# Will this change to a Trainium2 kernel pass its check?

The kernel runs 4 model parts in a row (falcon, t5enc, olmo, t5dec) on the 8 cores of one Trainium2 chip. It is written with Tile and Bass and kept as a source tree under src/, which a build step joins into one file. The check builds it, runs it in the instruction-level simulator with the race detector on, and compares the outputs with a reference. The source before the change passes.

## The change

~~~diff
--- a/src/common/exchange.py
+++ b/src/common/exchange.py
@@ -24,6 +24,7 @@
             )
         )
         self.slots, self.owed, self.groups, self.sent, self.over, self.taken = {}, {}, {}, {}, [], 0
+        self.arrived = {}
     def close(self):
         if self.cc is not None:
             self.settle_all()
@@ -98,9 +99,12 @@
     def arrive(self, name, aps=None, hold=False):
         counts, zones = self.owed.pop(name)
         assert len(set(counts.values())) == 1, (name, counts)
+        self.arrived[name] = zones
         return self.cc.wait_inc(
             self.slot(name), counts[0], acquire=zones if aps is None else aps, block_collective=hold
         )
+    def hold(self, name):
+        self.tc.nc.gpsimd.keepalive_nop([self.tc.nc.gpsimd.lower_ap(ap) for ap in self.arrived[name]])
     def arrive_at(self, rank, name, aps):
         return self.cc.wait_inc(self.slot(name), self.owed[name][0][rank], acquire=aps)
     def forget_owed(self, names):
--- a/src/falcon/down.py
+++ b/src/falcon/down.py
@@ -10,10 +10,10 @@
     sum_base = lambda: k.nc.vector.tensor_tensor(rest[:], k.x2[s][:], k.b_down[:], ALU.add)
     got = k.op(f"down{s}.base", {"dve": (0.6, k.scoped(f"down{s}", sum_base))}, [k.hid_ready[s][0]], 50 + s)
     for i, bank in ((1, "acc"), (2, "s0"), (3, "acc")):
-        k.summed, k.sent = _plan_other(k, s, i, bank)
+        k.summed[s, i], k.sent[s, i] = _plan_other(k, s, i, bank)
         if s < NS - 1:
             add = k.scoped(f"down{s}", lambda i=i: _add(k, s, i, rest[:]))
-            got = k.op(f"down{s}.{i}.add", {"dve": (dve_us(DC), add)}, [k.sent, got], 50 + s)
+            got = k.op(f"down{s}.{i}.add", {"dve": (dve_us(DC), add)}, [k.sent[s, i], got], 50 + s)
     return _plan_own(k, s, got)
 def _add(k, s, i, out):
     return k.nc.vector.tensor_tensor(out, k.rest[s][:], k.recv[s][:, i - 1, :], ALU.add)
@@ -47,7 +47,8 @@
     copied = k.op(f"{tag}.{i}.copy", {"act": (act_us(DC), lambda: None)}, [pe], 9, closes=[pe])
     name, engines, dst = f"part{s}_{i}", ALL_ENGINES if i == 1 else NEAR_ENGINES, k.recv[s][:, i - 1, :]
     return pe, k.exchange(name, to_distance(name, engines, i, part[:], dst), "down", [dst], [copied], 8, 3.0)
-def plan_rows_to_all(k, s, ready, summed, sent):
+def plan_rows_to_all(k, s, ready):
+    behind = (s + 1, 3 if s + 2 < NS else 1)
     nc, tag = k.nc, f"rows{s}"
     turned = Later(lambda: k.tagged("st", (P, DC // P, P), BF16, name="rows_t"))
     def turn():
@@ -66,18 +67,18 @@
         for n in range(2):
             columns_to_all(k.ex, f"sums{s}", landing[n:P:32], k.sum_rows[s][n:P:32, :], group="rows")
         k.ex.arrive(f"sums{s}", [k.landing_sums[s]])
-    t = k.op(f"{tag}.turn", {"pe": (mm_us(P, 4), k.scoped(tag, turn))}, [ready, summed], 49, opens="st")
+    t = k.op(f"{tag}.turn", {"pe": (mm_us(P, 4), k.scoped(tag, turn))}, [ready, k.summed[behind]], 49, opens="st")
     q = k.op(f"{tag}.squares", {"act": (act_us(DC), k.scoped(tag, squares))}, [ready], 8)
     o = k.op(f"{tag}.out", {"dve": (0.7, k.scoped(tag, out))}, [t, q], 5, closes=[t])
-    a = k.send(tag, send, [o, sent], 5, 12.0)
+    a = k.send(tag, send, [o, k.sent[behind]], 5, 12.0)
     b = k.send(f"gather{s}", lambda: _send_rows(k, s), [ready, a], 5, 4.0)
     k.op(f"store{s}", {"sp": (0.5, k.scoped(f"store{s}", lambda: _store_rows(k, s)))}, [b], 60)
 def _place(k, s, rank):
     first = max(r for r in k.natural[s] if r <= rank)
     return k.natural[s][first][:, rank - first, :]
-def _send_rows(k, s):
+def _send_rows(k, s, group="rows"):
     pieces = [(k.final[s][:], lambda rank: _place(k, s, rank))]
-    to_rank0(k.ex, {f"natural{s}": range(1, 8)}, pieces, own=False, lanes=lanes_to_rank0(small=False), group="rows")
+    to_rank0(k.ex, {f"natural{s}": range(1, 8)}, pieces, own=False, lanes=lanes_to_rank0(small=False), group=group)
 def _store_rows(k, s):
     pairs = []
     for first, places in {**k.natural[s], 0: k.final[s][:].unsqueeze(1)}.items():
@@ -88,11 +89,16 @@
                 dst = k.prog.outs[0][rows, :].rearrange("p (c n) -> p c n", n=DC)
                 pairs.append((dst[:, lo % 4 : lo % 4 + hi - lo, :], places[:, lo - first : hi - first, :]))
     store_rows(k.tc, pairs)
+def settle(k):
+    k.ex.settle("down")
+    k.ex.settle("rows")
+    k.ex.hold(f"rows{NS - 2}")
 def last_rows(k):
     s = NS - 1
     for i in (1, 2, 3):
         _add(k, s, i, (k.final[s] if i == 3 else k.rest[s])[:])
-    _send_rows(k, s)
+    k.natural[s][1] = k.tile(f"nat{s}", [P, 7, DC])
+    k.ex.land(k.natural[s][1])
+    _send_rows(k, s, "last")
     _store_rows(k, s)
-    k.ex.settle_all()
 
--- a/src/falcon/plan.py
+++ b/src/falcon/plan.py
@@ -11,8 +11,8 @@
     x=92, xn=100, h=108, w_qkv=124, v=148, ka=153, qa=161, pt=169, mix=181, junk=182,
     w_up2=92, w_up3=108,
     w_down1=124, w_down2=140, recv=156, part=168, rest=181,
-    final0=76, final1=77, final2=78, final3=63,
-    nat0=84, nat1=116, nat2=79, nat2_6=123, nat2_7=180, nat3=56,
+    final0=76, final1=77, final2=78, final3=132,
+    nat0=84, nat1=116, nat2=79, nat2_6=123, nat2_7=180, nat3=125,
 )
 BANKS = dict(acc=(0, 1), s0=(2,), s1=(3,), st=(4,), pv=(6, 7))
 def plan():
--- a/src/falcon/stages.py
+++ b/src/falcon/stages.py
@@ -56,19 +56,19 @@
         k.nc.gpsimd.memset(cols[:], 0.0)
     k.landing_sums, k.rest = landing_sums(), {}
     k.xT = [k.tile(f"xT{s}", [P, 8, DC], key="rows", plus=s * 8 * KB) for s in range(NS - 1)]
-    places = {"nat0": (0, 1, 7), "nat1": (1, 1, 7), "nat2": (2, 1, 5), "nat2_6": (2, 6, 1), "nat2_7": (2, 7, 1), "nat3": (3, 1, 7)}
+    places = {"nat0": (0, 1, 7), "nat1": (1, 1, 7), "nat2": (2, 1, 5), "nat2_6": (2, 6, 1), "nat2_7": (2, 7, 1)}
     k.natural = [{} for _ in range(NS)]
     for name, (s, first, n) in places.items():
         k.natural[s][first] = k.tile(name, [P, n, DC])
     k.recv = [k.tile(f"recv{s}", [P, 3, DC], key="recv", plus=s * 3 * KB) for s in range(NS)]
-    k.ex.open(24, [*k.recv, *k.xT, *k.landing_sums, *(t for slot in k.natural for t in slot.values())])
-    behind_slot, ready = guest(k, k.up_read[NS - 1][3]), {}
+    k.ex.open(25, [*k.recv, *k.xT, *k.landing_sums, *(t for slot in k.natural for t in slot.values())])
+    behind_slot, ready, k.summed, k.sent = guest(k, k.up_read[NS - 1][3]), {}, {}, {}
     for s in range(NS):
         ready[s] = plan_down(k, s)
         if s < NS - 1:
             behind_slot(s, ready[s])
         if s:
-            plan_rows_to_all(k, s - 1, ready[s - 1], k.summed, k.sent)
+            plan_rows_to_all(k, s - 1, ready[s - 1])
     k.planner.run()
     tiles = (k.xT[i // 2][:, block(i % 2, 4), :] for i in range(6))
     k.prog.next_x = NextX([t.rearrange("p c (b t) -> p (c b) t", t=P) for t in tiles], sums=k.landing_sums)
--- a/src/schedule.py
+++ b/src/schedule.py
@@ -9,7 +9,7 @@
 STAGES = (
     ("falcon", falcon.up_to_hidden),
     ("falcon", falcon.down_and_rows, ("t5enc", t5enc.plan_early), ("t5enc", t5enc.landing_sums)),
-    ("t5enc", t5enc.start, ("falcon", falcon_down.last_rows)),
+    ("t5enc", t5enc.start, ("falcon", falcon_down.settle), ("falcon", falcon_down.last_rows)),
     ("t5enc", t5enc.attention),
     ("t5enc", t5enc.hidden, ("olmo", olmo.load_half), ("t5dec", t5dec.load_source)),
     ("olmo", olmo.early),
--- a/src/t5enc/plan.py
+++ b/src/t5enc/plan.py
@@ -70,7 +70,7 @@
     return gain
 def weight(e, which, k, cols):
     return e.w_k[k // 8][:, k % 8, cols] if which == "w_k" else {"w_q": e.w_q, "w_v": e.w_v}[which][:, k, cols]
-def load_bias(e):
+def rest_loads(e):
     ins = e.ins
     strip = lambda h: bass.AP(ins["pos_bias"], h * NB, [[1, P], [1, STRIP]])
     loads = e.filled_parts("strip", HEADS, [P, STRIP], strip, "strips")
@@ -78,16 +78,15 @@
     e.g_m = e.tile("g_m", [P, 2])
     with e.nc.allow_non_contiguous_dma(reason="256 gains, 2 per partition"):
         e.stream.load([*loads, Load(e.g_m, ins["g_m"][:].rearrange("(m p) -> p m", p=P))])
-def rest_loads(e):
-    ins = e.ins
-    rows = ins["w_o"][:, :].rearrange("(r p j) n -> p r j n", p=P, j=2)
-    loads = [e.filled("w_o", [P, KD, CW], rows, lambda t: t[:].rearrange("p (r j) n -> p r j n", j=2))]
     halves = lambda key, k, n, name: e.filled_parts(
         key, 2, [P, k, n], lambda half: by_blocks(ins[name][block(half, k * P), :]), key
     )
     w_g, w_u, w_d = halves("w_g", 8, FC, "w_gate"), halves("w_u", 8, FC, "w_up"), halves("w_d", 4 * NF, CW, "w_down")
-    e.stream.load([*loads, w_g[0], w_u[0], w_g[1], w_u[1], *w_d])
-    e.w_o = loads[0].tile
+    rows = ins["w_o"][:, :].rearrange("(r p j) n -> p r j n", p=P, j=2)
+    w_o = e.filled("w_o", [P, KD, CW], rows, lambda t: t[:].rearrange("p (r j) n -> p r j n", j=2))
+    for part in ([*w_g, *w_u], [w_o], w_d):
+        e.stream.load(part)
+    e.w_o = w_o.tile
     e.w_g, e.w_u, e.w_d = ([one.tile for one in w] for w in (w_g, w_u, w_d))
 def early_tiles(e):
     t = lambda name, shape, dtype=BF16: e.tile(name, [P, *shape], dtype)
--- a/src/t5enc/stages.py
+++ b/src/t5enc/stages.py
@@ -9,7 +9,7 @@
 from src.t5enc.ffn import down, ffn_unit, ffn_up, send_hid, send_out, store_out
 from src.t5enc.oproj import ffn_columns, ffn_row, ffn_row_on_pool, ffn_stats, project_o, send_xy
 from src.t5enc.plan import (
-    RINGS, attention_tiles, early_tiles, ffn_tiles, load_bias, plan, plan_first_loads, rest_loads, start_tiles,
+    RINGS, attention_tiles, early_tiles, ffn_tiles, plan, plan_first_loads, rest_loads, start_tiles,
 )
 from src.t5enc.qkv import project_qk, project_v, row_broadcast, row_stats
 class Encoder(Layer):
@@ -39,16 +39,17 @@
     e.const.make("ones")
     nc.gpsimd.memset(e.ssq[3][:], 0.0)
     zero_one(nc, e.flip[:], [([[1, P]], 1 - P, 1)])
-def start(e, last_rows):
+def start(e, settle, last_rows):
     e.nc.scalar.preload_act_table_set("natural_log_exp_and_others")
     e.ring = e.banks(RINGS["start"])
     start_tiles(e)
-    load_bias(e)
+    settle()
+    rest_loads(e)
     run(START, start_steps(e))
-    last_rows()
-    rest_loads(e)
     for i in range(NT):
         own_blocks(e.nc.gpsimd, e.xres[:, :, block(i)], e.xT[i], e.prog.pid(e.nc.gpsimd))
+    last_rows()
+    e.nc.gpsimd.memset(e.tile("over_rows", [P, 8, NF * P], key="hid_all1")[0:1, 0, 0:1], 0.0)
 def attention(e):
     attention_tiles(e)
     e.ex.open(24, [*e.mix, *e.ssq, e.own])
~~~

## Review

The change moves final3 and nat3, splits the settling of falcon's exchanges into a new step, and reorders encoder loads. What do the slots, owed counts, land and open functions of src/common/exchange.py do with semaphores and arrivals?

~~~text
$ cat -n src/common/exchange.py | sed -n '1,80p'
1	from contextlib import ExitStack
2	import concourse.bass as bass
3	from concourse import mybir
4	from src.common.config import CHIP, ENG, N_CORES
5	from src.common.routes import ARMS, address, mask_of, rank_of
6	BY_SENDER = dict(repeat="R p f -> S p R f")
7	ROWS = dict(repeat="R p f -> S (R p) f")
8	SPREAD = dict(repeat="R (i j) f -> S (R i) (j f)", sizes={"i": 16, "j": 8})
9	TOKENS = dict(rearrange="R (S t) c -> S (t R) c")
10	TOKENS_STACKED = dict(rearrange="R (S t) c -> S (R t) c")
11	OWN_SENDS = "own sends"
12	class Group:
13	    def __init__(self, slot):
14	        self.slot, self.due, self.sources = slot, dict.fromkeys(range(N_CORES), 0), {r: [] for r in range(N_CORES)}
15	class Exchange:
16	    def __init__(self, tc):
17	        self.tc, self.cc = tc, None
18	    def open(self, slots, landing, alternate=False):
19	        self.close()
20	        self.landing, self.block = [t[:] for t in landing], ExitStack()
21	        self.cc = self.block.enter_context(
22	            self.tc.collective(
23	                replica_groups=CHIP, sems=slots, shared_outs=self.landing, alternate_barrier_sems=alternate
24	            )
25	        )
26	        self.slots, self.owed, self.groups, self.sent, self.over, self.taken = {}, {}, {}, {}, [], 0
27	    def close(self):
28	        if self.cc is not None:
29	            self.settle_all()
30	            assert self.taken == len(self.cc.sems) and not self.owed, (self.taken, list(self.owed))
31	            self.block.close()
32	            self.cc = None
33	    def land(self, *tiles):
34	        self.landing.extend(t[:] for t in tiles)
35	    def slot(self, name):
36	        if name not in self.slots:
37	            if self.over and name[0] != "settled":
38	                self.slots[name] = self.over.pop(0)
39	            else:
40	                assert self.taken < len(self.cc.sems), f"{name}: the block has {self.taken} semaphores"
41	                self.slots[name], self.taken = self.cc.sems[self.taken], self.taken + 1
42	        return self.slots[name]
43	    def reuse(self, *names):
44	        self.over += [self.slots[name] for name in names]
45	    def _group(self, name):
46	        if name not in self.groups:
47	            self.groups[name] = Group(self.slot(("settled", name)))
48	        return self.groups[name]
49	    def _owe(self, name, rank, count, aps):
50	        counts, zones = self.owed.setdefault(name, (dict.fromkeys(range(N_CORES), 0), []))
51	        counts[rank] += count
52	        zones.extend(ap for ap in aps if not any(ap is one for one in zones))
53	    def broadcast(self, name, dst, src, pattern, group=None):
54	        one = group and self._group(group)
55	        count = self.cc.remote_dma_broadcast_einops(
56	            dst, src, remote_sem=self.slot(name), local_sem=one.slot if one else None, **pattern
57	        )
58	        trigger = self.cc.last_trigger.ins
59	        self.sent.setdefault(name, []).append(trigger)
60	        self.tc.add_to_no_dep_group(OWN_SENDS, trigger)
61	        for rank in range(N_CORES):
62	            self._owe(name, rank, count, [dst])
63	            if one:
64	                one.due[rank] += self.tc.nc.gpsimd.remote_dma_broadcast_local_sem_inc
65	                one.sources[rank].append(src)
66	    def send(self, plan, group=None, then=None, engines=(ENG.Pool,), forget=False):
67	        one, seen = group and self._group(group), set()
68	        steps = {rank: plan(rank) for rank in range(N_CORES)}
69	        for rank, sends in steps.items():
70	            for name, moves in sends:
71	                self.slot(name)
72	                for lanes, _, dsts in moves:
73	                    for to, dst in dsts:
74	                        self._owe(name, to, len(lanes), [dst])
75	        for arm in self.tc.SwitchCoreId(list(engines), n=ARMS):
76	            rank = rank_of(arm)
77	            for name, moves in steps[rank]:
78	                transfers, taken = [], 0
79	                for lanes, src, dsts in moves:
80	                    mask = mask_of(lanes)
~~~

Lines 28 to 32 require that the semaphores taken equal those opened and that nothing is owed at close; lines 35 to 42 draw the slots. How do settle, settle_all, arrive and forget_owed end these, and what does each wait acquire?

~~~text
$ cat -n src/common/exchange.py | sed -n '80,159p'
80	                    mask = mask_of(lanes)
81	                    assert not mask & taken, (name, rank, lanes)
82	                    taken |= mask
83	                    to = []
84	                    for core, dst in dsts:
85	                        rid, pnc = address(arm, core, mask)
86	                        to.append(bass.Dst(dst, rid=rid, pnc=pnc, write_sem=self.slot(name).sem))
87	                    transfers.append(bass.RemoteDMATransfer(dma_engine_mask=mask, srcs=[src], dsts=to))
88	                    if one and rank not in seen:
89	                        one.sources[rank].append(src)
90	                sent = self.cc.remote_dma_fused(transfers, local_sem=one.slot if one else None)
91	                if forget:
92	                    self.tc.declare_no_dep(sent.ins, group=OWN_SENDS, reason="no bytes in common with them")
93	                if one and rank not in seen:
94	                    one.due[rank] += taken.bit_count()
95	            seen.add(rank)
96	            if then:
97	                then(rank)
98	    def arrive(self, name, aps=None, hold=False):
99	        counts, zones = self.owed.pop(name)
100	        assert len(set(counts.values())) == 1, (name, counts)
101	        return self.cc.wait_inc(
102	            self.slot(name), counts[0], acquire=zones if aps is None else aps, block_collective=hold
103	        )
104	    def arrive_at(self, rank, name, aps):
105	        return self.cc.wait_inc(self.slot(name), self.owed[name][0][rank], acquire=aps)
106	    def forget_owed(self, names):
107	        for name in names:
108	            self.owed.pop(name, None)
109	    def exchange(self, name, dst, src, pattern, group=None):
110	        self.broadcast(name, dst, src, pattern, group)
111	        return self.arrive(name)
112	    def settle(self, name):
113	        group = self.groups[name]
114	        due, group.due = group.due, dict.fromkeys(range(N_CORES), 0)
115	        sources, group.sources = group.sources, {r: [] for r in range(N_CORES)}
116	        if len(set(due.values())) == 1:
117	            every = []
118	            for ap in (ap for r in range(N_CORES) for ap in sources[r]):
119	                if not any(ap is one for one in every):
120	                    every.append(ap)
121	            self._settled(group, due[0], every)
122	        elif any(due.values()):
123	            for arm in self.tc.SwitchCoreId([ENG.Pool], n=ARMS):
124	                self._settled(group, due[rank_of(arm)], sources[rank_of(arm)])
125	    def _settled(self, group, count, sources):
126	        if count:
127	            self.cc.wait_inc(group.slot, count, acquire_for_writing=sources, block_collective=True)
128	    def settle_all(self, but=()):
129	        for name in self.groups:
130	            if name not in but:
131	                self.settle(name)
132	    def forget(self, name, inst):
133	        for trigger in self.sent[name]:
134	            every = mybir.DependencyQuery.ANY_SYNC
135	            self.tc.declare_no_dep(inst.ins, trigger, query=every, reason="the arrivals cover this core's own block")
136	        return inst
137	    def forget_all(self, inst):
138	        self.tc.declare_no_dep(inst.ins, group=OWN_SENDS, reason="the arrivals cover this core's own block")
139	        return inst
~~~

Lines 33 and 34 show that land extends the landing list after the block opens, and line 43 shows a pool of reused slots. Which exchanges, groups and waits does the unchanged src/falcon/down.py plan?

~~~text
$ cat -n src/falcon/down.py | sed -n '1,80p'
1	from src.common.config import ALU, BF16, F32, KB, P, block
2	from src.common.handover import columns_to_all, store_rows, to_rank0
3	from src.common.norms import in_two, square_sums
4	from src.common.pe import accumulate, transposes
5	from src.common.planner import Later, act_us, dve_us, mm_us
6	from src.common.routes import ALL_ENGINES, NEAR_ENGINES, lanes_to_rank0, to_distance
7	from src.falcon.config import DC, KF, NS
8	def plan_down(k, s):
9	    rest = k.rest[s] = k.tile(f"rest{s}", [P, DC], F32, key="rest", plus=s * 2 * KB)
10	    sum_base = lambda: k.nc.vector.tensor_tensor(rest[:], k.x2[s][:], k.b_down[:], ALU.add)
11	    got = k.op(f"down{s}.base", {"dve": (0.6, k.scoped(f"down{s}", sum_base))}, [k.hid_ready[s][0]], 50 + s)
12	    for i, bank in ((1, "acc"), (2, "s0"), (3, "acc")):
13	        k.summed, k.sent = _plan_other(k, s, i, bank)
14	        if s < NS - 1:
15	            add = k.scoped(f"down{s}", lambda i=i: _add(k, s, i, rest[:]))
16	            got = k.op(f"down{s}.{i}.add", {"dve": (dve_us(DC), add)}, [k.sent, got], 50 + s)
17	    return _plan_own(k, s, got)
18	def _add(k, s, i, out):
19	    return k.nc.vector.tensor_tensor(out, k.rest[s][:], k.recv[s][:, i - 1, :], ALU.add)
20	def _matmuls(k, s, i, acc, f0, count):
21	    pairs = ((k.hid[s][:, f, :], k.w_down[i][f // 4][:, f % 4, :]) for f in range(f0, f0 + count))
22	    return accumulate(k.nc, acc.opened()[:], pairs, start=f0 == 0, stop=f0 + count == KF)
23	def _plan_own(k, s, got):
24	    tag, bank = f"down{s}", "s1"
25	    acc = Later(lambda: k.tagged(bank, (P, DC), name="down"))
26	    steps = []
27	    for f0 in range(0, KF, 4):
28	        needs = [k.hid_ready[s][f0 // 4], k.ready_down[0][f0 // 4]]
29	        steps.append((f0, mm_us(DC, 4), lambda f0=f0: _matmuls(k, s, 0, acc, f0, 4), needs))
30	    first, prev = k.chain(f"{tag}.0", tag, bank, steps, 50 + s)
31	    out = (k.final[s] if s < NS - 1 else k.rest[s])[:]
32	    final = lambda: k.nc.vector.tensor_tensor(out, acc[:], k.rest[s][:], ALU.add)
33	    return k.op(f"{tag}.final", {"dve": (0.1 + dve_us(DC), k.scoped(tag, final))}, [prev, got], 5, closes=[first])
34	def _plan_other(k, s, i, bank):
35	    tag = f"down{s}"
36	    acc = Later(lambda: k.tagged(bank, (P, DC), name="down"))
37	    part = k.tile(f"part{s}_{i}", [P, DC], key="part", plus=(3 * s + i - 1) * DC * 2)
38	    def section():
39	        acc.open()
40	        done = {("act", 1): [part, acc[:]], ("pe", 1): [k.hid[s], *k.w_down[i]]}
41	        with k.relay.section(f"{tag}_{i}", done) as relay:
42	            relay.step("pe", _matmuls(k, s, i, acc, 0, KF))
43	            relay.wait(k.nc.scalar, "pe", 1)
44	            relay.step("act", k.nc.scalar.copy(part[:], acc[:]))
45	    deps = [*k.hid_ready[s], *k.ready_down[i]]
46	    pe = k.op(f"{tag}.{i}", {"pe": (mm_us(DC, KF), k.scoped(tag, section))}, deps, 50 + s, opens=bank)
47	    copied = k.op(f"{tag}.{i}.copy", {"act": (act_us(DC), lambda: None)}, [pe], 9, closes=[pe])
48	    name, engines, dst = f"part{s}_{i}", ALL_ENGINES if i == 1 else NEAR_ENGINES, k.recv[s][:, i - 1, :]
49	    return pe, k.exchange(name, to_distance(name, engines, i, part[:], dst), "down", [dst], [copied], 8, 3.0)
50	def plan_rows_to_all(k, s, ready, summed, sent):
51	    nc, tag = k.nc, f"rows{s}"
52	    turned = Later(lambda: k.tagged("st", (P, DC // P, P), BF16, name="rows_t"))
53	    def turn():
54	        t = turned.open()
55	        transposes(nc, ((t[:, b, :], k.final[s][:, block(b)]) for b in range(DC // P)), k.const.ident[:])
56	    def squares():
57	        square_sums(nc, k.turned[s][:], k.final[s][:], k.sums[s][:])
58	    def out():
59	        nc.vector.tensor_copy(k.turned[s][:].rearrange("p (b t) -> p b t", t=P), turned[:])
60	        in_two(nc.vector, k.sum_cols[s][:, 0:2], k.sums[s][:])
61	        nc.vector.transpose(k.sum_rows[s][:], k.sum_cols[s][:])
62	    def send():
63	        columns_to_all(k.ex, tag, k.xT[s][:], k.turned[s][:], group="rows")
64	        k.ex.arrive(tag)
65	        landing = k.landing_sums[s].rearrange("p (r c) -> p r c", r=8)
66	        for n in range(2):
67	            columns_to_all(k.ex, f"sums{s}", landing[n:P:32], k.sum_rows[s][n:P:32, :], group="rows")
68	        k.ex.arrive(f"sums{s}", [k.landing_sums[s]])
69	    t = k.op(f"{tag}.turn", {"pe": (mm_us(P, 4), k.scoped(tag, turn))}, [ready, summed], 49, opens="st")
70	    q = k.op(f"{tag}.squares", {"act": (act_us(DC), k.scoped(tag, squares))}, [ready], 8)
71	    o = k.op(f"{tag}.out", {"dve": (0.7, k.scoped(tag, out))}, [t, q], 5, closes=[t])
72	    a = k.send(tag, send, [o, sent], 5, 12.0)
73	    b = k.send(f"gather{s}", lambda: _send_rows(k, s), [ready, a], 5, 4.0)
74	    k.op(f"store{s}", {"sp": (0.5, k.scoped(f"store{s}", lambda: _store_rows(k, s)))}, [b], 60)
75	def _place(k, s, rank):
76	    first = max(r for r in k.natural[s] if r <= rank)
77	    return k.natural[s][first][:, rank - first, :]
78	def _send_rows(k, s):
79	    pieces = [(k.final[s][:], lambda rank: _place(k, s, rank))]
80	    to_rank0(k.ex, {f"natural{s}": range(1, 8)}, pieces, own=False, lanes=lanes_to_rank0(small=False), group="rows")
~~~

The patch moves final3 to 132 and nat3 to 125 in src/falcon/plan.py. Which other tiles are placed at those offsets in that file, and in what unit?

~~~text
$ cat -n src/falcon/plan.py | sed -n '1,80p'
1	from src.common.arena import X_AT, Plan
2	from src.common.config import KB
3	SBUF = dict(
4	    w_up0=0, w_up1=16,
5	    x_late=0,
6	    h_in=16,
7	    w_o=32, mix_in=48,
8	    h2=64,
9	    x2=80,
10	    mix_src=88,
11	    x=92, xn=100, h=108, w_qkv=124, v=148, ka=153, qa=161, pt=169, mix=181, junk=182,
12	    w_up2=92, w_up3=108,
13	    w_down1=124, w_down2=140, recv=156, part=168, rest=181,
14	    final0=76, final1=77, final2=78, final3=63,
15	    nat0=84, nat1=116, nat2=79, nat2_6=123, nat2_7=180, nat3=56,
16	)
17	BANKS = dict(acc=(0, 1), s0=(2,), s1=(3,), st=(4,), pv=(6, 7))
18	def plan():
19	    fixed = {name: at * KB for name, at in SBUF.items()}
20	    fixed["rows"] = X_AT["t5enc"]
21	    for s in range(3):
22	        fixed |= {f"sum_cols{s}": 91 * KB + 64 * s, f"sum_rows{s}": 91 * KB + 256 + 64 * s, f"sums{s}": 91 * KB + 512 + 32 * s}
23	    return Plan(fixed, [(189 * KB, 204 * KB)])
~~~

The patch makes nat3 a tile created in last_rows and opens 25 slots in place of 24. How does src/falcon/stages.py create the tiles and open the exchange?

~~~text
$ cat -n src/falcon/stages.py | sed -n '1,80p'
1	from src.common.config import F32, KB, KD, P, block
2	from src.common.handover import NextX
3	from src.common.planner import Planned
4	from src.falcon.attention import plan_attention, plan_exchange_mix
5	from src.falcon.config import DC, NB, NS
6	from src.falcon.down import plan_down, plan_rows_to_all
7	from src.falcon.mlp import plan_load_w_down, plan_load_w_up, plan_up
8	from src.falcon.oproj import plan_ln2, plan_loads_o, plan_o_proj
9	from src.falcon.plan import BANKS, plan
10	from src.falcon.qkv import plan_ln1_qkv
11	from src.falcon.start import plan_constants, plan_zero_scores
12	class Falcon(Planned):
13	    def __init__(self, prog):
14	        super().__init__(prog, "falcon", plan(), BANKS)
15	def up_to_hidden(k):
16	    k.w_up, k.ready_up, k.w_down, k.ready_down = {}, {}, {}, {}
17	    k.hid, k.hid_ready, k.up_read = {}, {}, {}
18	    k.h_mid = k.tile("h_mid", [P, 8, KD // 4 * P], key="h", plus=8 * KB)
19	    k.h_in = k.tile("h_in", [P, 8, KD // 2 * P])
20	    k.mix_in = [k.tile(f"mix_in{s}", [P, 8, 2, P], key="mix_in", plus=s * 4 * KB) for s in range(NS)]
21	    k.h2 = [k.tile(f"h2_{s}", [P, 4, 4, P], key="h2", plus=s * 4 * KB) for s in range(NS)]
22	    k.st2 = [k.tile(f"st2_{s}", [P, 4, 6], F32) for s in range(NS)]
23	    k.ex.open(18, [k.h_mid, k.h_in, *k.mix_in, *k.h2, *k.st2])
24	    plan_constants(k)
25	    plan_zero_scores(k)
26	    plan_ln1_qkv(k)
27	    plan_loads_o(k)
28	    k.junk = [(k.tile(f"junk{n}", [P, 512], key="junk", plus=n * KB), None) for n in range(2)]
29	    mix_src = [k.tile(f"mix_src{s}", [P, 2, 2, P], key="mix_src", plus=s * KB) for s in range(NS)]
30	    mixed = [plan_attention(k, j, mix_src[j // 2]) for j in range(NB)]
31	    sent = [plan_exchange_mix(k, s, mix_src[s], mixed[2 * s : 2 * s + 2]) for s in range(NS)]
32	    stats = [plan_o_proj(k, s, sent[s]) for s in range(NS)]
33	    k.h2_in = [plan_ln2(k, s, stats[s]) for s in range(NS)]
34	    qkv = lambda b: [k.k_done[b], k.q_done[b], k.v_done[b], k.v_done[b + 1]]
35	    plan_load_w_up(k, 0, k.x_read, 1.3, pace=k.k_done[4])
36	    plan_load_w_up(k, 2, [*k.x2_ready, k.x_done[1]], 1.4, pace=k.k_done[4])
37	    plan_load_w_up(k, 3, qkv(0) + qkv(2), 1.5, pace=k.k_done[4])
38	    plan_load_w_up(k, 1, qkv(4) + qkv(6), 1.6)
39	    for s in range(NS):
40	        after = [k.last_exp]
41	        if s:
42	            after.append(k.settle(f"settle_h2_{s - 1}", "h2", k.h2_in[s - 1], 8.0, 8.5))
43	        plan_up(k, s, [k.h2_in[s], k.o_done[2]], after)
44	    plan_load_w_down(k, 1, qkv(6), 1.7, pace=k.hid_ready[1][1])
45	    plan_load_w_down(k, 2, mixed, 1.8)
46	    plan_load_w_down(k, 3, k.up_read[3][0:1], 1.9)
47	    plan_load_w_down(k, 0, k.up_read[3][1:2], 2.0)
48	    k.planner.run()
49	    k.ex.settle_all()
50	def down_and_rows(k, guest, landing_sums):
51	    k.final = [k.tile(f"final{s}", [P, DC]) for s in range(NS)]
52	    k.turned = [k.tile(f"turned{s}", [P, DC]) for s in range(NS - 1)]
53	    k.sums = [k.tile(f"sums{s}", [P, 1], F32) for s in range(NS - 1)]
54	    k.sum_cols, k.sum_rows = ([k.tile(f"sum_{name}{s}", [P, 32]) for s in range(NS - 1)] for name in ("cols", "rows"))
55	    for cols in k.sum_cols:
56	        k.nc.gpsimd.memset(cols[:], 0.0)
57	    k.landing_sums, k.rest = landing_sums(), {}
58	    k.xT = [k.tile(f"xT{s}", [P, 8, DC], key="rows", plus=s * 8 * KB) for s in range(NS - 1)]
59	    places = {"nat0": (0, 1, 7), "nat1": (1, 1, 7), "nat2": (2, 1, 5), "nat2_6": (2, 6, 1), "nat2_7": (2, 7, 1), "nat3": (3, 1, 7)}
60	    k.natural = [{} for _ in range(NS)]
61	    for name, (s, first, n) in places.items():
62	        k.natural[s][first] = k.tile(name, [P, n, DC])
63	    k.recv = [k.tile(f"recv{s}", [P, 3, DC], key="recv", plus=s * 3 * KB) for s in range(NS)]
64	    k.ex.open(24, [*k.recv, *k.xT, *k.landing_sums, *(t for slot in k.natural for t in slot.values())])
65	    behind_slot, ready = guest(k, k.up_read[NS - 1][3]), {}
66	    for s in range(NS):
67	        ready[s] = plan_down(k, s)
68	        if s < NS - 1:
69	            behind_slot(s, ready[s])
70	        if s:
71	            plan_rows_to_all(k, s - 1, ready[s - 1], k.summed, k.sent)
72	    k.planner.run()
73	    tiles = (k.xT[i // 2][:, block(i % 2, 4), :] for i in range(6))
74	    k.prog.next_x = NextX([t.rearrange("p c (b t) -> p (c b) t", t=P) for t in tiles], sums=k.landing_sums)
~~~

The patch joins the two load functions of the encoder and adds a tile with key hid_all1. Where does src/t5enc/plan.py place the encoder's tiles?

~~~text
$ cat -n src/t5enc/plan.py | sed -n '1,80p'
1	from concourse import bass
2	from src.common.arena import X_AT, Plan
3	from src.common.config import ALU, BF16, CW, D, F32, KB, KD, P, block
4	from src.common.planner import Later, dve_us
5	from src.common.stream import Load, by_blocks
6	from src.t5enc.config import (
7	    DH, FC, HEADS, NB, NF, NT, N_HID, N_NEXT, N_PB, N_PT, N_SEND, N_SN, N_XY, SSQ_GROUPS, STRIP, T,
8	)
9	SBUF = dict(
10	    w_g=0,
11	    strips=20,
12	    w_u=56,
13	    w_o=76, qt=84, kt=87,
14	    w_k=92, w_q=100, w_v=108,
15	    w_d=164,
16	)
17	MIX = 92 * KB
18	HID = (116 * KB, 126 * KB, 92 * KB, 102 * KB)
19	XYRAW = 136 * KB
20	SSQ = 189 * KB + 1344
21	SN = X_AT["olmo"]
22	PB = SN + N_SN * T * 4
23	PT = PB + N_PB * T * 2
24	BANKS = dict(pt=(0, 1), o=2, s=(4, 6))
25	RINGS = dict(start=(5, 2, 4, 3, 0, 1, 6, 7), attention=(3,), hand_over=(4, 5, 6, 7, 3), ffn=range(8))
26	def plan():
27	    fixed = {name: at * KB for name, at in SBUF.items()}
28	    for i in range(6):
29	        fixed |= {f"xy{i}": X_AT["t5enc"] + 4 * KB * i, f"mix{i}": MIX + 4 * KB * i, f"rows{i}": SN + 4 * KB * i}
30	        fixed[f"hid_all{i}"] = HID[i % N_HID]
31	    fixed |= {f"sn{n}": SN + T * 4 * n for n in range(N_SN)}
32	    fixed |= {f"pb{n}": PB + T * 2 * n for n in range(N_PB)}
33	    fixed |= {f"pt{n}": PT + T * 2 * n for n in range(N_PT)}
34	    fixed["xyraw"] = XYRAW
35	    at = 20 * KB
36	    for names, size in (
37	        (("gu0", "gu1", "gu2"), 4 * P), (("gl0", "gl1", "gl2"), 2 * P), (("rb2_0", "rb2_1"), 4 * P),
38	        (("hid0", "hid1", "hid2"), 10 * P), (("sst0", "sst1"), 512),
39	        ([f"outp{n}" for n in range(NT)], 2 * CW),
40	    ):
41	        for name in names:
42	            fixed[name], at = at, at + size
43	    fixed |= {"g_a": 204 * KB, "g_rows": 205 * KB - 256 - 128, "own": X_AT["olmo own"]}
44	    fixed |= {f"ssq_in{n}": SSQ + 512 * n for n in range(3)}
45	    fixed |= {"sumc0": 124 * KB, "sumc1": 124 * KB + 512, "g_m": 139 * KB}
46	    rest = [(204 * KB + 32, 204 * KB + 896 - 256), (184 * KB, 187 * KB), (90 * KB, 92 * KB)]
47	    return Plan(fixed, [(189 * KB, SSQ), (SSQ + 2 * KB, 204 * KB), *rest], BANKS)
48	def plan_first_loads(e, host, after):
49	    nc, rows = e.nc, e.tile("g_rows", [KD, P])
50	    halves = e.filled_parts("w_k", 2, [P, 8, CW], lambda n: by_blocks(e.ins["w_k"][block(n, D // 2), :]), "w_k")
51	    w_q, w_v = (e.filled(name, [P, KD, CW], by_blocks(e.ins[name])) for name in ("w_q", "w_v"))
52	    e.w_k, e.w_q, e.w_v, e.g_a = [one.tile for one in halves], w_q.tile, w_v.tile, e.tile("g_a", [P, KD])
53	    emit = lambda: e.stream.soft(rows[:], e.ins["g_a"][:].rearrange("(k p) -> k p", p=P))
54	    loaded = host.op("t5enc.g_rows", {"pool": (1.0, emit)}, [after], 54, lag=16.0)
55	    turned = Later(lambda: host.tagged("st", (P, KD), BF16, name="gains_t"))
56	    turn = lambda: nc.tensor.transpose(turned.open()[:], rows[:], e.const.ident[0:KD, 0:KD])
57	    t = host.op("t5enc.turn_gains", {"pe": (0.1, turn)}, [loaded], 49, opens="st")
58	    copy = lambda: nc.vector.tensor_copy(e.g_a[:], turned[:])
59	    gains = host.op("t5enc.gains", {"dve": (0.1, copy)}, [t], 5, closes=[t])
60	    def gained(w, k, lo, n):
61	        by = e.g_a[:, k : k + n].unsqueeze(2).broadcast_to([P, n, CW])
62	        return lambda: nc.vector.tensor_tensor(w[:, lo : lo + n, :], w[:, lo : lo + n, :], by, ALU.mult)
63	    weights = ((("w_k", 0.5, halves[0], 0), ("w_k", 0.5, halves[1], 8)), (("w_q", 1.0, w_q, 0), ("w_v", 1.0, w_v, 0)))
64	    ready = {(n, k): host.load(f"t5enc.{n}{k}", size, [one], [after], prio=55) for n, size, one, k in sum(weights, ())}
65	    def gain(slot, behind):
66	        for n, _, one, k in weights[slot - 1] if slot else ():
67	            for lo in range(0, one.tile.shape[1], 2):
68	                ways = {"dve": (dve_us(2 * CW), gained(one.tile, k + lo, lo, 2))}
69	                host.op(f"t5enc.{n}{k + lo}.gained", ways, [ready[n, k], gains, behind], 95)
70	    return gain
71	def weight(e, which, k, cols):
72	    return e.w_k[k // 8][:, k % 8, cols] if which == "w_k" else {"w_q": e.w_q, "w_v": e.w_v}[which][:, k, cols]
73	def load_bias(e):
74	    ins = e.ins
75	    strip = lambda h: bass.AP(ins["pos_bias"], h * NB, [[1, P], [1, STRIP]])
76	    loads = e.filled_parts("strip", HEADS, [P, STRIP], strip, "strips")
77	    e.bias = [one.tile for one in loads]
78	    e.g_m = e.tile("g_m", [P, 2])
79	    with e.nc.allow_non_contiguous_dma(reason="256 gains, 2 per partition"):
80	        e.stream.load([*loads, Load(e.g_m, ins["g_m"][:].rearrange("(m p) -> p m", p=P))])
~~~

The patch's last sends go through to_rank0 with the new group last. How does src/common/handover.py wait for them, and what does store_rows do at rank 0?

~~~text
$ cat -n src/common/handover.py | sed -n '1,80p'
1	import concourse.bass as bass
2	from src.common.config import CW, ENG, P
3	from src.common.exchange import BY_SENDER, SPREAD, TOKENS
4	from src.common.routes import ARMS, rank_of, reach
5	class NextX:
6	    def __init__(self, rows, own=None, sums=None):
7	        self.rows, self.own, self.sums, self.behind = rows, own, sums, None
8	def columns_to_all(ex, name, x, src, group=None):
9	    ex.broadcast(name, x, src, BY_SENDER, group)
10	def tokens_to_all(ex, name, x, src, group=None):
11	    ex.broadcast(name, x, src, SPREAD, group)
12	def own_tokens(ex, name, own, src, group=None):
13	    ex.exchange(name, own, src, TOKENS, group)
14	def own_columns(engine, out, x, pid):
15	    engine.tensor_copy(out, x[:, bass.ds(pid * CW, CW)])
16	def own_blocks(engine, out, x, pid):
17	    pairs = x.rearrange("p (r m) t -> p r m t", m=CW // P)
18	    engine.tensor_copy(out.unsqueeze(1), pairs[:, bass.ds(pid, 1), :, :])
19	def on_rank0(tc, engine, emit):
20	    for arm in tc.SwitchCoreId([engine], n=ARMS):
21	        if rank_of(arm) == 0:
22	            emit()
23	def _store(tc, pairs, **how):
24	    for out, rows in pairs:
25	        tc.nc.sync.dma_start(out=out, in_=rows, **how)
26	def store_rows(tc, pairs, **how):
27	    on_rank0(tc, ENG.SP, lambda: _store(tc, pairs, **how))
28	def to_rank0(ex, sets, pieces, *, own=True, lanes=reach, wait=True, group=None, stores=None):
29	    name_of = {rank: name for name, ranks in sets.items() for rank in ranks}
30	    def plan(rank):
31	        if rank == 0 and not own or rank not in name_of:
32	            return []
33	        return [(name_of[rank], [(lanes(rank, 0), src, [(0, dst(rank))])]) for src, dst in pieces]
34	    def then(rank):
35	        if rank != 0 or not wait:
36	            return
37	        for name, ranks in sets.items():
38	            if name is not None:
39	                ex.arrive_at(0, name, [dst(r) for r in ranks for _, dst in pieces])
40	            if stores:
41	                _store(ex.tc, stores(ranks))
42	    ex.send(plan, group, then, (ENG.Pool, ENG.SP) if stores else (ENG.Pool,))
43	    if wait:
44	        ex.forget_owed(sets)
~~~

src/falcon/stages.py line 51 still creates final3 at the start of down_and_rows, now at 132 KB where the table puts w_down1 from 124 to 140 KB. Where does plan_load_w_down in src/falcon/mlp.py put the four w_down weights, and with which keys?

~~~text
$ cat -n src/falcon/mlp.py | sed -n '1,75p'
1	from concourse import bass
2	from src.common.config import ACTF, KB, KD, P, block
3	from src.common.pe import project_T
4	from src.common.planner import Later, mm_us
5	from src.common.routes import xor_index
6	from src.common.stream import by_blocks
7	from src.falcon.config import DC, KF
8	from src.falcon.start import column
9	def _plan_parts(k, key, shape, src, name, deps, prio, pace):
10	    loads = k.filled_parts(f"{name}_", 4, shape, lambda part: lambda: by_blocks(src(part)), key)
11	    ops = [k.load(f"{name}.{part}", 0.5, [one], deps, prio=prio, pace=pace) for part, one in enumerate(loads)]
12	    return [one.tile for one in loads], ops
13	def plan_load_w_up(k, q, deps, prio, pace=None):
14	    def rows(i):
15	        row = xor_index(k.prog.pid(k.nc.sync) % 4, i) * DC
16	        return k.ins["w_up"][bass.ds(row, DC), q * 512 : (q + 1) * 512]
17	    k.w_up[q], k.ready_up[q] = _plan_parts(k, f"w_up{q}", [P, 4, 512], rows, f"w_up{q}", deps, prio, pace)
18	def plan_load_w_down(k, i, deps, prio, pace=None):
19	    def columns(part):
20	        column = xor_index(k.prog.pid(k.nc.sync) % 4, i) * DC
21	        return k.ins["w_down"][part * 4 * P : (part + 1) * 4 * P, bass.ds(column, DC)]
22	    key = ("w_up1", "w_down1", "w_down2", "w_up0")[i]
23	    k.w_down[i], k.ready_down[i] = _plan_parts(k, key, [P, 4, DC], columns, f"w_down{i}", deps, prio, pace)
24	def plan_up(k, s, arrived, after):
25	    nc, tag = k.nc, f"up{s}"
26	    over = {} if s == 0 else dict(key="h2", plus=(s - 1) * 4 * KB)
27	    hid = k.tile(f"hid{s}", [P, KF, P], **over)
28	    k.hid[s], k.hid_ready[s], k.up_read[s] = hid, [], []
29	    for q in range(4):
30	        acc, steps = Later(lambda: k.tagged("acc", (P, 4, P), name="up")), []
31	        for f in range(4):
32	            def pe(q=q, f=f, acc=acc):
33	                weight = lambda d, f: k.w_up[q][d // 4][:, d % 4, block(f)]
34	                project_T(nc, lambda f: acc.opened()[:, f, :], weight, lambda d: k.h2[s][:, d // 4, d % 4, :], [f])
35	            steps.append((f"{q}.{f}", mm_us(P, KD), pe, [*arrived, *k.ready_up[q]]))
36	        first, prev = k.chain(tag, tag, "acc", steps, 40 + s)
37	        k.up_read[s].append(prev)
38	        def act(q=q, acc=acc):
39	            for f in range(4):
40	                last = nc.scalar.activation(
41	                    hid[:, 4 * q + f, :], acc[:, f, :], ACTF.Gelu_apprx_tanh, bias=column(k, "b_up", 4 * q + f)
42	                )
43	            return last
44	        deps = [prev, k.ready_vec["b_up"], *after]
45	        k.hid_ready[s].append(k.op(f"{tag}.{q}.gelu", {"act": (1.1, k.scoped(tag, act))}, deps, 6, closes=[first]))
~~~

In mlp.py line 22 the key w_down1 holds weight 1. HID places hid_all1 at 126 KB while nat3 goes to 125 and final3 to 132. What are T and FF in src/t5enc/config.py?

~~~text
$ cat -n src/t5enc/config.py | sed -n '1,30p'
1	from src.common.config import ALL8, N_CORES, P
2	T, FF = 768, 5120
3	NT = T // P
4	HEADS, DH = 4, 64
5	FC = FF // N_CORES
6	NF = FC // P
7	RMS_EPS = 1e-6
8	NB = 2 * T - 1
9	STRIP = T + (NT - 1) * P
10	N_SN, N_PB, N_PT = 2, 4, 8
11	N_XY = 3
12	N_HID = 4
13	N_SEND = 3
14	SSQ_GROUPS = ((0,), (1,), (2, 3), (4, 5))
15	N_NEXT = 2
16	def input_shard_spec():
17	    cols = (None, ALL8)
18	    return {
19	        "w_q": cols, "w_k": cols, "w_v": cols, "pos_bias": (ALL8, None), "w_o": cols, "g_m": (ALL8,),
20	        "w_gate": cols, "w_up": cols, "w_down": cols,
21	    }
~~~

hold uses keepalive_nop and lower_ap. Which lines of docs/ describe overlapping tiles, keepalive_nop, shared_outs and block_collective?

~~~text
$ grep -rnE 'keepalive_nop|shared_outs|block_collective|offset=|released|slot .*free|alternate_barrier|acquire_for_writing|overlapping' docs
(library or docs, not printed)
~~~

The docs grep pointed to docs/trainium-docs/programming-models/02-tile.md lines 48 to 65 on Tile offsets. Does an overlapping tile release the earlier tile at its creation or its first write, and what of a later read of the earlier tile or another core's write?

~~~text
$ cat -n docs/trainium-docs/programming-models/02-tile.md | sed -n '44,96p'
(library or docs, not printed)
~~~

The Tile page says that the first write of a tile placed by offset waits for the last use of the tiles written before it on its bytes. By the key and 3 KB a slot, recv3 lies at 156+9=165 to 168 KB, inside w_d from 164 KB, and last_rows still reads recv3 after w_d loads. On which queue does src/common/stream.py issue a load, and what does it wait for?

~~~text
$ cat -n src/common/stream.py | sed -n '1,75p'
1	from src.common.config import P
2	from src.common.order import behind, see
3	class Load:
4	    def __init__(self, tile, src, out=None):
5	        self.tile, self.src, self.out = tile, src, tile[:] if out is None else out
6	    def ends(self):
7	        return self.out, self.src() if callable(self.src) else self.src
8	def by_rows(matrix):
9	    return matrix.rearrange("(p k) c -> p k c", p=P)
10	def by_blocks(matrix):
11	    return matrix.rearrange("(k p) c -> p k c", p=P)
12	def one_row(vector):
13	    return vector.rearrange("(o c) -> o c", o=1)
14	def on_all(vector):
15	    return vector.unsqueeze(0).broadcast_to((P, *vector.shape))
16	SMALL = 1024
17	class Stream:
18	    RING, SIDE = 16, 4
19	    def __init__(self, tc):
20	        self.tc, self.nc = tc, tc.nc
21	        sems = lambda name, count: [tc.alloc_semaphore(f"{name}{n}") for n in range(count)]
22	        self.ring, self.side = sems("ring", self.RING), sems("side", self.SIDE)
23	        self.turn = {id(self.ring): 0, id(self.side): 0}
24	    def load(self, loads, *, depth=RING, desc=None, gate=(), after=None):
25	        if gate:
26	            see(self.nc.sync, gate)
27	        section = self._section(loads, self.nc.sync, self.ring, depth, desc)
28	        if after is not None:
29	            behind(self.tc, section, after, "leave the DMA engines to what comes first")
30	        return section
31	    def load_parts(self, loads):
32	        for one in loads:
33	            out, src = one.ends()
34	            last = self.nc.sync.dma_start(out=out, in_=src)
35	        return last
36	    def aside(self, loads, queue):
37	        return self._section(loads, queue, self.side, self.SIDE, None)
38	    def soft(self, out, in_):
39	        return self.nc.gpsimd.dma_start(out=out, in_=in_)
40	    def _section(self, loads, queue, ring, depth, desc):
41	        first = self.turn[id(ring)]
42	        self.turn[id(ring)] = (first + len(loads)) % depth
43	        turns = [(ring[(first + n) % depth], one) for n, one in enumerate(loads)]
44	        ends = [one.ends() for one in loads]
45	        count, done = {}, {}
46	        for sem, one in turns:
47	            count[sem.name] = count.get(sem.name, 0) + 16
48	            done[sem, count[sem.name]] = [one.tile]
49	        count.clear()
50	        with self.tc.tile_critical(done=done, name="stream"):
51	            section = self.tc.active_crit_inst
52	            for n, ((sem, _), (out, src)) in enumerate(zip(turns, ends)):
53	                if count.get(sem.name):
54	                    queue.wait_ge(sem, count[sem.name])
55	                how = {} if desc is None else dict(max_dma_last_dim=desc)
56	                queue.dma_start(out=out, in_=src, **how).then_inc(sem, 16)
57	                count[sem.name] = count.get(sem.name, 0) + 16
58	        return section
~~~

Loads through stream.py's load stand on the sync queue as sections. One hazard is the memset of over_rows, a tile whose bytes cover final3's, traced before attention's closing settle names final3. Whether acquire_for_writing keeps its tile's bytes stays open. The hazards worked through are nat3 over w_down1, w_d over recv3, the 25 slots, and over_rows over final3. Does the check stop on the closing wait that names final3 behind the memset?

## Verdict

1. The change puts nat3 at 125 to 132 KB and final3 at 132 to 133 KB, inside w_down1 from 124 KB (falcon/plan.py), and lands nat3 after the block opens. A core's rows2 turn and send now follow down3.1, the last planned matmuls on w_down1; hold makes Pool name rows2's arrival ahead of the natural3 send. That likely orders nat3's remote writes.
2. Slots: 12 parts, 3 rows, 3 sums, 4 naturals, and settled down, rows and last make 25, as opened.
3. w_d (164 KB on) lies over recv3 (165 to 168 KB), which last_rows reads later. stream.py loads on the sync queue and the adds run on nc.vector, so the load likely just waits.
4. The weightiest risk is over_rows. hid_all1 starts at 126 KB and spans 8*5*128*2 bytes, 10 KB, so it covers final3. Its Pool memset is traced in start. The removed settle_all stood at the end of last_rows; group last is now settled by close in attention's open, where _settled issues a Pool wait naming final3 (exchange.py 125 to 127).
5. The Tile page says the first write of a tile placed by offset waits for the last use of tiles written before it on its bytes, and that in a manual_schedule region, on an engine whose order it fixes, the need for a pool slot that just a later instruction of that engine can free is a deadlock of the compile. Whether that wait is a use was not shown and is open; it likely is, so the memset waits for a later Pool instruction.

Forecast: deadlock.

## The check

~~~text
tile_stack_falcon_t5_olmo_t5dec.py: 50 modules, 3293 lines
E   concourse.bass_interp.DeadlockException: Deadlock detected!
E   Tile over_rows_12609 (needed by I-12610, InstMemset from src/t5enc/stages.py:52) is waiting for a slot of tag 'offset=129024 bytes=10240 bufs=1 align_bytes=32' of pool 'arena' (bufs=1); live tiles on the bytes of that tag's free slots: final3_6789.
E   Tile mem0_14028 (needed by I-25902, InstRemoteWaitInc from src/common/stream.py:50) is waiting for a slot of tag 'offset=77824 bytes=4096 bufs=1 align_bytes=32' of pool 'arena' (bufs=1); live tiles on the bytes of that tag's free slots: w_o_11924.
E   If tiles on the same bytes must be live at the same time, give one of them other bytes, for example with offset= or a larger ring window.
Core 0 deadlocked waiting for tile slot over_rows_12609 (space=SB, bytes=1310720, tag=Some("offset=129024 bytes=10240 bufs=1 align_bytes=32_arena_95")) in I-12610
Core 0 deadlocked waiting for tile slot mem0_14028 (space=SB, bytes=524288, tag=Some("offset=77824 bytes=4096 bufs=1 align_bytes=32_arena_95")) in I-25902
(cores stuck: [0]; every core's waits and its program are in check.log)
1 failed
~~~

## Finding the cause

The check did stop at the build: over_rows, needed by the memset, waits for final3's bytes, and a second line names mem0 behind w_o. What does check.log list as waiting or unscheduled around final3, I-12610 and the settle of group last?

~~~text
$ grep -rnE 'final3_6789|I-12610|over_rows|w_o_11924|w_d|recv3|exchange\.py:127' check.log
6:Core 0, ins I-12629, BassTileSwitchBlock from src/common/exchange.py:127 deadlocked waiting for instruction I-12610, InstMemset from src/t5enc/stages.py:52 to start in instruction I-12629
131:Core 0, ins I-12854, InstRemoteDMABroadcastHostgenTriggerAnt from src/common/exchange.py:21 deadlocked waiting for instruction I-12629, BassTileSwitchBlock from src/common/exchange.py:127 to start in instruction I-12854
2715:Core 0, ins I-14321, InstRemoteDMABroadcastHostgenTriggerAnt from src/common/exchange.py:56 deadlocked waiting for instruction I-12610, InstMemset from src/t5enc/stages.py:52 to start in instruction I-14321
2719:Core 0, ins I-14323, InstRemoteWaitInc from src/common/exchange.py:103 deadlocked waiting for instruction I-12610, InstMemset from src/t5enc/stages.py:52 to start in instruction I-14323
7194:Core 0, ins I-17494, BassTileSwitchBlock from src/common/exchange.py:127 deadlocked waiting for instruction I-14602, InstTensorCopy from src/t5enc/ffn.py:65 to complete in instruction I-17494
7195:Core 0, ins I-17494, BassTileSwitchBlock from src/common/exchange.py:127 deadlocked waiting for instruction I-14875, InstTensorCopy from src/t5enc/ffn.py:65 to complete in instruction I-17494
7196:Core 0, ins I-17494, BassTileSwitchBlock from src/common/exchange.py:127 deadlocked waiting for instruction I-15483, InstTensorCopy from src/t5enc/ffn.py:65 to complete in instruction I-17494
7197:Core 0, ins I-17494, BassTileSwitchBlock from src/common/exchange.py:127 deadlocked waiting for instruction I-16847, InstTensorCopy from src/t5enc/ffn.py:65 to complete in instruction I-17494
7198:Core 0, ins I-17494, BassTileSwitchBlock from src/common/exchange.py:127 deadlocked waiting for instruction I-16546, InstTensorCopy from src/t5enc/ffn.py:65 to complete in instruction I-17494
7199:Core 0, ins I-17494, BassTileSwitchBlock from src/common/exchange.py:127 deadlocked waiting for instruction I-16189, InstTensorCopy from src/t5enc/ffn.py:65 to complete in instruction I-17494
7200:Core 0, ins I-17494, BassTileSwitchBlock from src/common/exchange.py:127 deadlocked waiting for instruction I-15817, InstTensorCopy from src/t5enc/ffn.py:65 to complete in instruction I-17494
7201:Core 0, ins I-17494, BassTileSwitchBlock from src/common/exchange.py:127 deadlocked waiting for instruction I-12854, InstRemoteDMABroadcastHostgenTriggerAnt from src/common/exchange.py:21 to start in instruction I-17494
7202:Core 0, ins I-17494, BassTileSwitchBlock from src/common/exchange.py:127 deadlocked waiting for instruction I-17493, InstRemoteWaitInc from src/common/exchange.py:131 to start in instruction I-17494
7709:Core 0, ins I-17848, InstTensorScalarPtr from src/olmo/attention.py:18 deadlocked waiting for instruction I-17494, BassTileSwitchBlock from src/common/exchange.py:127 to start in instruction I-17848
[cut]
~~~

The message names final3 as the live tile under over_rows but not its pending user. Which users of final3 does the changed last_rows trace, and in what order do send, store and settle now stand in src/falcon/down.py?

~~~text
$ cat -n src/falcon/down.py | sed -n '74,105p'
74	    b = k.send(f"gather{s}", lambda: _send_rows(k, s), [ready, a], 5, 4.0)
75	    k.op(f"store{s}", {"sp": (0.5, k.scoped(f"store{s}", lambda: _store_rows(k, s)))}, [b], 60)
76	def _place(k, s, rank):
77	    first = max(r for r in k.natural[s] if r <= rank)
78	    return k.natural[s][first][:, rank - first, :]
79	def _send_rows(k, s, group="rows"):
80	    pieces = [(k.final[s][:], lambda rank: _place(k, s, rank))]
81	    to_rank0(k.ex, {f"natural{s}": range(1, 8)}, pieces, own=False, lanes=lanes_to_rank0(small=False), group=group)
82	def _store_rows(k, s):
83	    pairs = []
84	    for first, places in {**k.natural[s], 0: k.final[s][:].unsqueeze(1)}.items():
85	        end = first + places.shape[1]
86	        for lo, hi in ((first, min(end, 4)), (max(first, 4), end)):
87	            if lo < hi:
88	                rows = slice((2 * s + lo // 4) * P, (2 * s + lo // 4 + 1) * P)
89	                dst = k.prog.outs[0][rows, :].rearrange("p (c n) -> p c n", n=DC)
90	                pairs.append((dst[:, lo % 4 : lo % 4 + hi - lo, :], places[:, lo - first : hi - first, :]))
91	    store_rows(k.tc, pairs)
92	def settle(k):
93	    k.ex.settle("down")
94	    k.ex.settle("rows")
95	    k.ex.hold(f"rows{NS - 2}")
96	def last_rows(k):
97	    s = NS - 1
98	    for i in (1, 2, 3):
99	        _add(k, s, i, (k.final[s] if i == 3 else k.rest[s])[:])
100	    k.natural[s][1] = k.tile(f"nat{s}", [P, 7, DC])
101	    k.ex.land(k.natural[s][1])
102	    _send_rows(k, s, "last")
103	    _store_rows(k, s)
~~~

The memset is named at src/t5enc/stages.py line 52, which the change wrote. What stands in front of the memset and behind it in start and attention of the changed file?

~~~text
$ cat -n src/t5enc/stages.py | sed -n '40,62p'
40	    nc.gpsimd.memset(e.ssq[3][:], 0.0)
41	    zero_one(nc, e.flip[:], [([[1, P]], 1 - P, 1)])
42	def start(e, settle, last_rows):
43	    e.nc.scalar.preload_act_table_set("natural_log_exp_and_others")
44	    e.ring = e.banks(RINGS["start"])
45	    start_tiles(e)
46	    settle()
47	    rest_loads(e)
48	    run(START, start_steps(e))
49	    for i in range(NT):
50	        own_blocks(e.nc.gpsimd, e.xres[:, :, block(i)], e.xT[i], e.prog.pid(e.nc.gpsimd))
51	    last_rows()
52	    e.nc.gpsimd.memset(e.tile("over_rows", [P, 8, NF * P], key="hid_all1")[0:1, 0, 0:1], 0.0)
53	def attention(e):
54	    attention_tiles(e)
55	    e.ex.open(24, [*e.mix, *e.ssq, e.own])
56	    attention_banks(e)
57	    e.ring = e.banks(RINGS["attention"])
58	    e.s = [e.bank("s", [P, 1024], n=n) for n in range(2)]
59	    run(ATTENTION, attention_steps(e))
60	def hidden(e, halves, sources):
61	    attention_banks(e)
62	    ffn_tiles(e)
~~~

check.log line 6 shows the exchange.py 127 switch I-12629 waiting for the memset I-12610 to start; line 131 puts attention's opening behind I-12629. last_rows ends at down.py line 103 without settling group last. Does settling it there, ahead of the memset, let the build and run finish?

The memset at t5enc/stages.py line 52 needs over_rows' slot (offset 129024, 10240 bytes) while final3 is live there. final3 starts at 132 KB, byte 135168, within 129024 to 139264. Its last user is likely the Pool wait of group last: _settled names the sent source in acquire_for_writing. The change took settle_all off the end of last_rows, so the wait comes in the close at exchange.py line 19, in attention's open, after the memset. check.log line 6 has the switch I-12629 of exchange.py line 127 waiting for the memset to start, while the memset waits for final3. The removed settle_all, together with final3's move to 132 KB and the new memset, sets the cycle off. The mem0 line is likely its consequence.

~~~diff
--- a/src/falcon/down.py
+++ b/src/falcon/down.py
@@ -101,4 +101,5 @@
     k.ex.land(k.natural[s][1])
     _send_rows(k, s, "last")
     _store_rows(k, s)
+    k.ex.settle("last")
 
~~~

The wait for group last is traced ahead of the memset, so final3's last use precedes over_rows and the build likely finishes. The close in attention then finds nothing due for that group. The run likely passes, with nat3's writes ordered by the hold on rows2.

~~~text
tile_stack_falcon_t5_olmo_t5dec.py: 50 modules, 3294 lines
Relative error of output 0 in the simulator: 4.741e-03
Relative error of output 1 in the simulator: 6.374e-03
Relative error of output 2 in the simulator: 7.238e-03
Relative error of output 3 in the simulator: 8.209e-03
1 passed
~~~

## Why

The change placed final3 at 132 KB, inside the 10 KB of over_rows from 126 KB, and took settle_all off the end of last_rows in src/falcon/down.py. The wait of group last, which names final3, then came with the close in attention's open, after the memset of over_rows in src/t5enc/stages.py. At the build, that memset waited for final3's bytes, while the switch of exchange.py line 127 waited for the memset to start. Adding k.ex.settle("last") after _store_rows, and nothing else, made the check pass; the runs do not isolate the need for hold or any other order.

In the source before the change and the version that passed, the settle naming final3 was traced before the next tile written on its bytes, w_u or over_rows; in the failing version it was traced after.

Read before the verdict: src/common/exchange.py:1-80, src/common/exchange.py:80-159, src/falcon/down.py:1-80, src/falcon/plan.py:1-80, src/falcon/stages.py:1-80, src/t5enc/plan.py:1-80, src/common/handover.py:1-80, src/falcon/mlp.py:1-75, src/t5enc/config.py:1-30, docs/trainium-docs/programming-models/02-tile.md:44-96, src/common/stream.py:1-75.
